# Will this change to a Trainium2 kernel pass its check?

The kernel runs 3 model parts in a row (internlm, longf, tinymoe) on the 8 cores of one Trainium2 chip. It is written with Tile and Bass and kept as a source tree under src/, which a build step joins into one file. The check builds it, runs it in the instruction-level simulator with the race detector on, and compares the outputs with a reference. The source before the change passes.

## The change

~~~diff
--- a/src/common/program.py
+++ b/src/common/program.py
@@ -11,12 +11,11 @@
         self.marks = Marks(tc)
         self.stream = Stream(tc, self.marks)
         self.flips = Banks(self.arena, [0, 1])
-        self.spread = Banks(self.arena, [2, 3, 4, 5])
         self.pairs = Banks(self.arena, [2, 3])
         self.wide = Banks(self.arena, [2, 3, 4, 5], width=2)
         self.turns = Banks(self.arena, [5, 4])
         self.mixes = Banks(self.arena, [5])
-        self.heads = Banks(self.arena, [6, 7])
+        self.heads = Banks(self.arena, [7, 6])
         self.parts = Banks(self.arena, [4, 5])
         self.far = Banks(self.arena, [6, 7])
         self.near = Banks(self.arena, [2, 3])
--- a/src/internlm/attention.py
+++ b/src/internlm/attention.py
@@ -5,7 +5,7 @@
 from src.internlm.config import HEAD, QUERIES, SCALE, TILES
 BANK_TILES = 4
 def score(k, plan, i, g):
-    ring = k.pairs if i < BANK_TILES else k.wide
+    ring = (k.pairs if i else k.parts) if i < BANK_TILES else k.wide
     out = ring.take("score", [P, i + 1, P], F32)
     query, keys = plan.qkT[:, i, g, :], plan.qkT[:, :, QUERIES, :]
     for first in range(0, i + 1, BANK_TILES):
@@ -13,21 +13,23 @@
         k.nc.tensor.matmul(out[:, first:last, :], lhsT=query, rhs=keys[:, first:last, :], start=True, stop=last <= i)
     chain(k.nc, out[:, i, :], [(k.consts.ident[:], k.consts.upto[:])], start=False)
     return out
+def score_heads(k, plan, i):
+    plan.scores[i] = [score(k, plan, i, g)[:].rearrange("t j r -> t (j r)") for g in range(QUERIES)]
 def begin_weights(k, plan, i):
-    scores = [score(k, plan, i, g)[:].rearrange("t j r -> t (j r)") for g in range(QUERIES)]
     tiles = plan.weighted[i] = [plan.weights.take() for _ in range(QUERIES)]
     flat = [t[:].rearrange("t j r -> t (j r)")[:, : (i + 1) * P] for t in tiles]
     plan.scored[i] = flat, plan.small.take()[:]
-    exponents(k.nc, flat, scores, SCALE, plan.scored[i][1])
+    exponents(k.nc, flat, plan.scores[i], SCALE, plan.scored[i][1])
 def end_weights(k, plan, i):
     normalize(k.nc, *plan.scored[i])
 def weigh(k, plan, i):
+    score_heads(k, plan, i)
     begin_weights(k, plan, i)
     end_weights(k, plan, i)
-def flip_weights(k, plan, i):
+def flip_weights(k, plan, i, engines=("dve", "act")):
     count = i + 1
     turned = plan.weightsT.take()
-    for g, engine in enumerate(("dve", "act")):
+    for g, engine in enumerate(engines):
         bank = k.turns.take("turn", [P, count, P], BF16)
         flip(k.nc, bank, [plan.weighted[i][g][:, j, :] for j in range(count)], k.consts.ident)
         copy(k.nc, engine, turned[:, :count, g, :], bank[:])
--- a/src/internlm/loads.py
+++ b/src/internlm/loads.py
@@ -13,7 +13,7 @@
         yield Load(tile, tile[:], k.ins[f"internlm_{name}"][rows, :].rearrange("(i p) e -> p i e", p=P))
 def first_loads(k, plan):
     x = [Load(plan.x[i], plan.x[i][:], k.ins["internlm_x"][i * P : (i + 1) * P, :]) for i in range(TILES)]
-    yield Load(plan.gain_row, plan.gain_row[:], k.ins["internlm_g_a"][:].unsqueeze(0), "scalar")
+    yield Load(plan.gain_raw, plan.gain_raw[:], k.ins["internlm_g_a"][:].rearrange("(p s) -> p s", s=STEPS), "scalar")
     yield x[0]
     yield from projection_loads(k, plan, 0, (1, 2))
     yield x[1]
--- a/src/internlm/output.py
+++ b/src/internlm/output.py
@@ -11,9 +11,9 @@
     bank = banks.take("share", [P, columns.stop - columns.start], F32)
     chain(k.nc, bank[:], [(plan.mixed[i][:, g, :], plan.w_o[:, g, columns]) for g in range(QUERIES)])
     return bank[:]
-def near_part(k, link, plan, i):
+def near_part(k, link, plan, i, engines=("act", "dve")):
     part = plan.near_part.take()
-    for columns, engine in zip(HALVES, ("act", "dve")):
+    for columns, engine in zip(HALVES, engines):
         copy(k.nc, engine, part[:, columns], share(k, k.parts, plan, i, columns))
     rows.scatter(link, plan.near_parts[i][:], part[:])
 def near_sum(k, link, plan, i):
@@ -33,7 +33,7 @@
     part = part[:] if i == 0 else part[:, :, FAR]
     for width, first, count, mine in ((FAR_COLUMNS, READ, BANK_OWNERS, FAR), (NEAR_COLUMNS, 0, CORES // 2, FIRST))[: 2 if i == 0 else 1]:
         for owners, columns in by_owners(first, width, count):
-            bank = share(k, k.parts, plan, i, columns)
+            bank = share(k, k.parts if i == 1 else k.far, plan, i, columns)
             copy(k.nc, engines[n % len(engines)], part[:, owners, mine], bank.rearrange("t (s c) -> t s c", c=width))
             n += 1
     link.scatter(plan.far_parts[i][:], part, "R t S c -> S t R c")
--- a/src/internlm/plan.py
+++ b/src/internlm/plan.py
@@ -1,4 +1,4 @@
-from src.common.arena import A, B, C, D, Ring
+from src.common.arena import A, C, D, Ring
 from src.common.memory import GATHERED, WORK, WORK_END, X_OWN, Y_ALL
 from src.common.types import BF16, CORES, F32, P
 from src.internlm.config import (
@@ -41,16 +41,15 @@
         self.y_far = s.take("y_far", [P, PACK], BF16, "crit2-moe")
         self.far = k.nc.dram_tensor("far", [CORES, P, PACK], BF16)
         self.first_xT = a.sbuf("first_xT", [P, STEPS, P], BF16, A + 8192, "attn1-attn2")
-        self.near_part = Ring(a, "near_part", [P, READ], BF16, B + 33_792, 2, "attn1-attn2")
-        self.far_part = Ring(a, "far_part", [P, CORES, BOTH], BF16, B + 25_600, 2, "proj1-attn2")
+        self.near_part = s.ring("near_part", [P, READ], BF16, 2, "attn1-attn2")
+        self.far_part = Ring(a, "far_part", [P, CORES, BOTH], BF16, A + 28_672, 2, "proj1-attn2")
         self.junk = Ring(a, "junk", [P, WIDTH], BF16, A + 24_576, 1, "load-attn1")
-        self.xg = Ring(a, "xg", [P, WIDTH], BF16, A + 28_672, 2, "load-attn1")
-        self.gain = a.sbuf("gain", [P, WIDTH], BF16, B + 25_600, "load-attn1")
-        self.gain_row = a.sbuf("gain_row", [1, WIDTH], BF16, B + 29_696, "load")
         s = k.area(WORK, WORK_END)
         self.angles = [
             [s.take(name, [P, len(part), HEAD // 2], BF16, "load-attn1") for name in ("cos", "sin")] for part in ANGLE_PARTS
         ]
+        self.gain_raw = s.take("gain_raw", [P, STEPS], BF16, "load")
+        self.gain = s.take("gain", [P, STEPS], F32, "load-attn1")
         self.root = s.take("root", [P, TILES], F32, "load-attn1")
         self.mean_square = s.take("mean_square", [P, TILES], F32, "load-attn1")
         self.raw = s.ring("raw", [P, TURNED, HEAD], BF16, 1, "attn1")
@@ -62,8 +61,8 @@
         self.weightsT = s.ring("weightsT", [P, TILES, QUERIES, P], BF16, 1, "attn1")
         self.small = s.ring("small", [P, 4, QUERIES], F32, 4, "attn1")
         self.mix = k.area(X_OWN, Y_ALL).ring("mix", [P, QUERIES, P], BF16, TILES, "attn1-attn2")
-        self.scaled, self.flipped, self.projected, self.raws, self.heads = {}, {}, {}, {}, {}
-        self.scored, self.weighted, self.mixed = {}, {}, {}
+        self.flipped, self.projected, self.raws, self.heads = {}, {}, {}, {}
+        self.scores, self.scored, self.weighted, self.mixed = {}, {}, {}, {}
     def angles_of(self, i):
         part = next(n for n, tiles in enumerate(ANGLE_PARTS) if i in tiles)
         return [t[:, i - ANGLE_PARTS[part][0], :] for t in self.angles[part]]
--- a/src/internlm/tokens.py
+++ b/src/internlm/tokens.py
@@ -2,18 +2,18 @@
 from src.common.evac import copy
 from src.common.norms import inverse_root, mean_square
 from src.common.pe import flip
-from src.common.types import ALU, BF16, F32, P
-from src.internlm.config import EPS, FAR_COLUMNS, NEAR_COLUMNS, READ, STEPS, WIDTH, spot
+from src.common.types import BF16, P
+from src.internlm.config import CHUNKS, EPS, FAR_COLUMNS, NEAR_COLUMNS, READ, STEPS, WIDTH, spot
 HALF = STEPS // 2
-def spread_gain(k, plan):
-    size = WIDTH // 4
-    for n in range(4):
-        columns, bank = slice(n * size, (n + 1) * size), k.spread.take("gain", [P, size], F32)
-        k.nc.tensor.matmul(bank[:], lhsT=k.consts.row(0, 1, P), rhs=plan.gain_row[:, columns], start=True, stop=True)
-        copy(k.nc, ("dve", "act")[n % 2], plan.gain[:, columns], bank[:])
-def scale_tokens(k, plan, i):
-    plan.scaled[i] = plan.xg.take()
-    k.nc.vector.tensor_tensor(plan.scaled[i][:], plan.x[i][:], plan.gain[:], ALU.mult)
+def widen_gain(k, plan):
+    k.nc.vector.tensor_copy(plan.gain[:], plan.gain_raw[:])
+def scale_weights(k, plan, chunk, weights):
+    size = STEPS // CHUNKS
+    for n in range(size):
+        gain = plan.gain[:, chunk * size + n : chunk * size + n + 1]
+        for w in weights:
+            rows = plan.w[chunk][w][:, n, :]
+            k.nc.vector.tensor_scalar_mul(rows, rows, gain)
 def statistics(k, plan, i, core):
     one = slice(i, i + 1)
     mean_square(k.nc, plan.mean_square[:, one], plan.x[i][:], WIDTH, plan.junk.take()[:])
@@ -24,7 +24,7 @@
         k.nc.gpsimd.tensor_copy(mine[:, FAR_COLUMNS:], plan.x[i][:, bass.ds(core * NEAR_COLUMNS, NEAR_COLUMNS)])
 def flip_tokens(k, plan, i):
     xT = plan.flipped[i] = plan.xT.take() if i else plan.first_xT
-    blocks = plan.scaled[i][:].rearrange("t (p s) -> t s p", s=STEPS)
+    blocks = plan.x[i][:].rearrange("t (p s) -> t s p", s=STEPS)
     for half, engine in enumerate(("dve", "act")):
         bank = k.flips.take("flip", [P, HALF, P], BF16)
         flip(k.nc, bank, [blocks[:, half * HALF + s, :] for s in range(HALF)], k.consts.ident)
--- a/src/longf/near.py
+++ b/src/longf/near.py
@@ -34,11 +34,12 @@
     row_stats(k.nc, scratch[:, 12:14], halves, scratch[:, 0:12])
     standardize(k.nc, [out[:, half] for half in HALVES], halves, scratch[:, 12:14], EPS, scratch[:, 14:17], k.consts.half[:count, :])
 def norm_mid(k, plan):
-    norm_rows(k, plan, plan.near_wide[:], plan.near_out)
+    plan.near_mid = plan.near_wide.take()
+    norm_rows(k, plan, plan.near_mid[:], plan.near_out)
 def flip_mid(k, plan):
     for h, engine in enumerate(("act", "dve")):
         bank = k.flips.take("flip", [P, STEPS // 2, NEAR], BF16)
-        flip(k.nc, bank, cut(plan.near_wide[:, HALVES[h]]), k.consts.ident)
+        flip(k.nc, bank, cut(plan.near_mid[:, HALVES[h]]), k.consts.ident)
         for n in range(STEPS // 2):
             s = h * STEPS // 2 + n
             gain, bias = norm_of(plan, "a", s)
@@ -59,10 +60,11 @@
         chain(k.nc, out[h][:, n * P : (n + 1) * P], [(plan.near_midT[:, s, :], k.consts.eighth[:])], start=False, stop=False)
 def lower(k, link, plan):
     pairs = [(plan.near_hidden[:, f, :], plan.w_down[:, f, :]) for f in range(HIDDEN_STEPS)]
+    part = plan.near_wide.take()
     for h, engine in enumerate(("act", "dve")):
         wide_chain(k, plan.near_down, pairs, False, True, [h])
-        copy(k.nc, engine, plan.near_part[:, HALVES[h]], plan.near_down[h][:])
-    rows.scatter(link, plan.near_parts[:], plan.near_part[:])
+        copy(k.nc, engine, part[:, HALVES[h]], plan.near_down[h][:])
+    rows.scatter(link, plan.near_parts[:], part[:])
 def sum_parts(k, link, plan):
     out = half_tiles(k, "near_sum", NEAR_OWN)
     wide_chain(k, out, [(plan.near_owners[:], plan.near_parts[:])], True, True)
--- a/src/longf/plan.py
+++ b/src/longf/plan.py
@@ -27,19 +27,19 @@
         s = k.area(WORK, WORK_END - 1760)
         self.mix = s.take("mix2", [P, TOKENS], BF16, "attn2-ffn2")
         self.mix_all = s.take("mix2_all", [P, CORES, OWN], BF16, "attn2-ffn2")
-        self.near_wide = s.take("near_wide", [NEAR, WIDTH], BF16, "crit2")
         self.scored, self.weighted, self.flipped = {}, {}, {}
     def _near(self, k):
         a = k.arena
         s = k.area(LATE, LATE + 4096)
         self.xT = s.ring("x2T", [P, STEPS, P], BF16, 2, "attn2-crit2")
+        self.last_xT = a.sbuf("last_x2T", [P, STEPS, P], BF16, WORK_END - 3296, "crit2")
         self.near_mix = s.take("near_mix", [P, NEAR], BF16, "attn2-crit2")
         self.near_owners = s.take("near_owners", [NEAR, NEAR_OWN], BF16, "attn2-crit2")
         self.picks = [s.take("pick", [P, NEAR], BF16, "attn2-crit2") for _ in range(2)]
         s = k.area(LATE + 4096, LATE + 8192)
         self.near_hidden = s.take("near_hidden", [P, HIDDEN_STEPS, NEAR], BF16, "crit2")
         self.near_midT = s.take("near_midT", [P, STEPS, NEAR], BF16, "crit2")
-        self.near_part = s.take("near_part", [NEAR, WIDTH], BF16, "crit2")
+        self.near_wide = s.ring("near_wide", [NEAR, WIDTH], BF16, 1, "crit2")
         s = k.area(D + 3520, D + 8192)
         self.near_mix_all = s.take("near_mix_all", [P, CORES, NEAR], BF16, "load-crit2")
         self.near_parts = s.take("near_parts", [NEAR, WIDTH], BF16, "load-crit2")
@@ -60,8 +60,9 @@
         self.y = s.take("y2", [P, HALF], BF16, "ffn2-out")
         s = k.area(WEIGHTS2 + 4608, WEIGHTS2 + 13_824)
         self.part = [s.take("part2", [P, CORES, STEPS // 2, OWN], BF16, "moe") for _ in range(2)]
-        s = k.area(GATHERED + 12_288, GATHERED + 20_480)
+        s = k.area(GATHERED, GATHERED + 6144)
         self.midT_all = s.take("mid2T_all", [P, CORES, STEPS, OWN], BF16, "ffn2")
+        s = k.area(D + 34_816, D + 36_864)
         self.x_own = s.take("x2_own", [P, HALF], BF16, "ffn2")
         self.eighth = s.take("b_down_eighth", [P, STEPS], F32, "ffn2")
         s = k.area(D + 28_672, D + 36_864)
--- a/src/longf/tokens.py
+++ b/src/longf/tokens.py
@@ -5,7 +5,7 @@
 def rows_of(before, j):
     return before.y_near[FIRST_TILE + j][:]
 def flip_tokens(k, plan, before, j):
-    plan.flipped[j] = plan.xT.take()
+    plan.flipped[j] = plan.xT.take() if j < TILES - 1 else plan.last_xT
     bank = k.flips.take("flip", [P, STEPS, P], BF16)
     flip(k.nc, bank, cut(rows_of(before, j)), k.consts.ident)
     copy(k.nc, "act" if j == TILES - 1 else "dve", plan.flipped[j][:], bank[:])
--- a/src/schedule.py
+++ b/src/schedule.py
@@ -60,8 +60,8 @@
             "load_w_o": lambda: self.load(loads1.output_loads(k, p, self.core)),
             "stats": lambda i: tokens1.statistics(k, p, i, self.pool_core),
             "flip": lambda i: tokens1.flip_tokens(k, p, i),
-            "spread_gain": lambda: tokens1.spread_gain(k, p),
-            "scale": lambda i: tokens1.scale_tokens(k, p, i),
+            "widen_gains": lambda: tokens1.widen_gain(k, p),
+            "scale": lambda c, *weights: tokens1.scale_weights(k, p, c, weights),
             "kv": kv,
             "q": q,
             "raise_heads": lambda i: qkv1.scale_heads(k, p, i),
@@ -76,9 +76,10 @@
             "weigh": lambda i: attention1.weigh(k, p, i),
             "begin_weights": lambda i: attention1.begin_weights(k, p, i),
             "end_weights": lambda i: attention1.end_weights(k, p, i),
-            "flip_weights": lambda i: attention1.flip_weights(k, p, i),
+            "flip_weights": lambda i, *engines: attention1.flip_weights(k, p, i, engines or ("dve", "act")),
+            "score": lambda i: attention1.score_heads(k, p, i),
             "mix": lambda i: attention1.mix_values(k, p, i),
-            "near_part": lambda i: output1.near_part(k, self.link, p, i),
+            "near_part": lambda i, *engines: output1.near_part(k, self.link, p, i, engines or ("act", "dve")),
             "near_sum": lambda i: output1.near_sum(k, self.link, p, i),
             "far_part": lambda i, *engines: output1.far_part(k, self.link, p, i, engines or ("act", "dve")),
             "far_sum": lambda i: output1.far_sum(k, p, i),
@@ -88,9 +89,10 @@
         }
     def longf(self):
         k, p = self.k, self.two
+        def own_links():
+            self.connect([t[:] for t in (p.mix_all, p.midT_all, *p.parts)], 4, "own")
         def last_links():
-            arrivals = (p.mix_all, p.midT_all, *p.parts, self.three.parts, self.three.y_all)
-            self.connect([*(t[:] for t in arrivals), self.one.far[:, :, :]], 8, "last")
+            self.connect([p.midT_all[:], self.three.parts[:], self.three.y_all[:], self.one.far[:, :, :]], 4, "last")
         group = attention2.near_group()
         tile = attention2.tile_group
         near_steps = (
@@ -132,7 +134,7 @@
             "flip2": lambda j: tokens2.flip_tokens(k, p, self.one, j),
             "project2": lambda j: qkv2.project(k, p, j),
             "flip_heads2": lambda j: qkv2.flip_heads(k, p, j),
-            "links": last_links,
+            "links": lambda n: (own_links, last_links)[n](),
             "load_heads": lambda: self.load(loads2.head_loads(k, p, self.pool_core)),
             "load_biases": lambda: self.load(loads2.bias_loads(k, p, self.core)),
             "load_rows": lambda: self.load(loads2.row_loads(k, p)),
--- a/src/score.py
+++ b/src/score.py
@@ -7,7 +7,8 @@
     return lambda *numbers, after=None: Step(name, numbers, after)
 stats = step("stats")
 flip = step("flip")
-spread_gain = step("spread_gain")
+widen_gains = step("widen_gains")
+score = step("score")
 scale = step("scale")
 load_w_o = step("load_w_o")
 kv = step("kv")
@@ -71,35 +72,34 @@
 load_lift = step("load_lift")
 load_lower = step("load_lower")
 INTERNLM = (
-    spread_gain(), wake(20), scale(0), flip(0), stats(0), load_w_o(), load_biases(), load_rows(), load_lift(0, 0),
-    kv(0, 0), scale(1), flip(1), stats(1), kv(0, 1), raise_key(), turn_key(), scale(2), load_heads(),
-    kv(1, 0), kv(1, 1), flip_key(), flip(2), stats(2), q(1, 0), q(1, 1), scale(3), raise_heads(1), turn(1), kv(2, 0),
-    flip(3), stats(3), kv(2, 1), flip_heads(1), q(2, 0), begin_weights(1), q(2, 1), raise_heads(2), end_weights(1), turn(2),
-    kv(3, 0), late_consts(), kv(3, 1), flip_weights(1), q(3, 0), flip_heads(2), mix(1), q(3, 1), raise_heads(3), begin_weights(2), turn(3),
-    near_part(1), q(0, 0), flip_heads(3), end_weights(2), begin_weights(3), flip_weights(2), mix(2), q(0, 1), end_weights(3),
-    flip_weights(3), near_part(2), mix(3), wake(5), near_part(3), raise_query(), turn_query(),
+    wake(36), widen_gains(), flip(0), stats(0), scale(0, 1, 2), load_w_o(), load_biases(), load_rows(), load_lift(0, 0),
+    kv(0, 0), flip(1), stats(1), scale(1, 1, 2), kv(0, 1), raise_key(), turn_key(), load_heads(),
+    kv(1, 0), kv(1, 1), flip_key(), flip(2), stats(2), scale(0, 0), q(1, 0), scale(1, 0), q(1, 1), raise_heads(1), turn(1), kv(2, 0),
+    flip(3), stats(3), kv(2, 1), flip_heads(1), q(2, 0), score(1), begin_weights(1), q(2, 1), raise_heads(2), end_weights(1), turn(2),
+    kv(3, 0), late_consts(), near_consts(), kv(3, 1), flip_weights(1), q(3, 0), flip_heads(2), mix(1), q(3, 1), raise_heads(3),
+    score(2), begin_weights(2), turn(3), near_part(1, "act", "act"), q(0, 0), flip_heads(3), end_weights(2), score(3),
+    flip_weights(2, "act", "act"), begin_weights(3), mix(2), q(0, 1), end_weights(3), flip_weights(3), near_part(2), mix(3), wake(5),
+    near_part(3), raise_query(), turn_query(),
 )
 CROSSING = (
-    near_sum(1), near_sum(2), near_sum(3), mark_sent(1), load_lift(0, 1, after=1), load_lift(1, 1), near_consts(),
-    flip2(0), stats(4), project2(0), flip2(1), scale(4), flip_heads2(0), project2(1), flip_heads2(1), flip2(2), project2(2), flip_heads2(2),
+    near_sum(1), flip(4), near_sum(2), near_sum(3), mark_sent(1), load_lift(0, 1, after=1), load_lower(0),
+    stats(4), flip2(0), project2(0), flip2(1), flip_heads2(0), project2(1), flip_heads2(1), flip2(2), project2(2), flip_heads2(2),
 )
 LONGF = (
-    near_attend(0), near_attend(1), near(0), wake(10), near_attend(2), near_attend(3), mark_sent(2), load_lower(1, after=2),
-    flip(4), kv(4, 0), kv(4, 1), flip_rows(), flip_query(),
-    near(1), q(4, 0), q(4, 1), near(2), near(3), near(4), near(5), near(6),
-    raise_heads(4), turn(4), far_part(1), flip_heads(4), far_part(2),
-    near(7), mark_sent(3), load_lift(1, 0, after=3), load_small(),
-    begin_weights(4), far_part(3), end_weights(4), flip_weights(4), weigh(0), mix(4), near_part(4), flip_weights(0), mix(0), widen_gain(),
+    near_attend(0), near_attend(1), near(0), kv(4, 0), near_attend(2), near_attend(3), mark_sent(2), load_lift(1, after=2), load_small(),
+    kv(4, 1), q(4, 0), q(4, 1), flip_rows(), flip_query(), raise_heads(4), score(0), begin_weights(0),
+    near(1), turn(4), end_weights(0), near(2), far_part(1, "act"), near(3), near(4), near(5), near(6),
+    flip_weights(0), flip_heads(4), mix(0), score(4), begin_weights(4),
+    near(7), mark_sent(3), load_lift(2, 1, after=3), load_lift(2, 0), end_weights(4), flip_weights(4), wake(8), mix(4), widen_gain(),
 )
 TINYMOE = (
-    flip3(), near_sum(4), lift(0, 0), far_part(4), lift(0, 1), far_part(0), load_lift(2, 1), lift(0, 2), flip2(3), project2(3), load_lift(2, 0),
-    far_sum(1), far_sum(2), flip_heads2(3), lift(0, 3), weigh2(0), weigh2(1), flip_weights2(0), mix2(0), far_sum(3),
-    flip_weights2(1), mix2(1), lift(1, 0), weigh2(2), far_sum(4), lift(1, 1), flip_weights2(2), mix2(2), weigh2(3), far_sum(0), load_own(), links(),
-    lift(1, 2), flip_weights2(3), mix2(3), own(0), load_lower(0), load_lift(3),
-    load_lower(2), scales(), send_far(), lift(1, 3), factors(), gate(0), gate(1),
-    spread_norm(0), spread_norm(1), lower(0), lift(2, 0), lift(2, 1), own(1), lift(2, 2), lift(2, 3), own(2), mark_sent(6),
-    load_lift(4, after=6), load_lower(3), load_lower(4), gate(2), lower(1), expert(3), own_lift(0), own_lift(1), own_lift(2),
-    own_lower(0), own_lower(1), own_lower(2), own(3), own_lower(3), own_lower(4), own_lower(5), own(4),
-    store_near(1, 2, 3, 4), store_far(), expert(4), own(5), lower(4), finish(0), own(6), own(7), finish(1), finish(2),
+    flip3(), near_part(4), lift(0, 0), scales(), lift(0, 1), far_part(2), factors(), lift(0, 2), lift(0, 3),
+    load_lift(3), near_sum(4), gate(0), weigh2(0), lift(1, 0), flip_weights2(0), far_part(3), lift(1, 1), mix2(0), weigh2(1),
+    lift(1, 2), flip_weights2(1), far_part(4), lift(1, 3), mix2(1), gate(1), flip2(3), far_part(0), load_lower(1), project2(3), lift(2, 0),
+    flip_heads2(3), lift(2, 1), load_own(), links(0), weigh2(2), weigh2(3), lift(2, 2), flip_weights2(2), lift(2, 3), flip_weights2(3),
+    mix2(2), mix2(3), own(0), load_lower(2), gate(2), lower(0), load_lift(4), load_lower(3), far_sum(1), far_sum(2), far_sum(3), spread_norm(0),
+    spread_norm(1), lower(1), far_sum(4), far_sum(0), own(1), lower(2), load_lower(4), own(2), expert(3), own_lift(0), own_lift(1), own_lift(2),
+    own_lower(0), own_lower(1), own_lower(2), own(3), own_lower(3), own_lower(4), own_lower(5), own(4), links(1), send_far(),
+    store_near(1, 2, 3, 4), expert(4), own(5), store_far(), lower(4), finish(0), own(6), own(7), finish(1), finish(2),
 )
 
--- a/src/tinymoe/plan.py
+++ b/src/tinymoe/plan.py
@@ -5,7 +5,7 @@
 MATRIX = 12_288
 PLACES = (
     (B, "load-moe", B + 2 * MATRIX, "crit2-moe"),
-    (A, "crit2-moe", A + 2 * MATRIX, "attn2-moe"),
+    (A, "crit2-moe", A + 2 * MATRIX, "crit2-moe"),
     (C + MATRIX, "ffn2-moe", C, "moe"),
     (B, "moe2", B + 2 * MATRIX, "moe2"),
     (A, "moe2", A + 2 * MATRIX, "moe2"),
@@ -18,7 +18,7 @@
             self.gate.append(a.sbuf("gate", [P, STEPS, HIDDEN], BF16, lift, lift_life))
             self.up.append(a.sbuf("up", [P, STEPS, HIDDEN], BF16, lift + MATRIX, lift_life))
             self.down.append(a.sbuf("down", [P, HIDDEN_STEPS, WIDTH], BF16, lower, lower_life))
-        s = k.area(WORK + 2048, WORK_END - 1760)
+        s = k.area(WORK + 2048, WORK_END - 3296)
         self.gated = s.ring("gated", [P, HIDDEN_STEPS, TOKENS], F32, 2, "moe-moe2")
         self.lifted = s.ring("lifted", [P, HIDDEN_STEPS, TOKENS], F32, 2, "moe-moe2")
         self.hT = s.take("hT", [P, STEPS, TOKENS], BF16, "moe-moe2")
@@ -37,7 +37,7 @@
         self.gain_raw = s.take("gain3", [P, STEPS // 2, 2], BF16, "attn2-moe2")
         self.gain = s.take("gain3_wide", [P, STEPS // 2, 2], F32, "attn2-moe2")
         self.gates = s.take("gates", [TOKENS, EXPERTS], BF16, "attn2-moe2")
-        s = k.area(GATHERED, GATHERED + 10_240)
+        s = k.area(GATHERED + 6144, GATHERED + 20_480)
         self.parts = s.take("parts3", [TOKENS, CORES, COLUMNS], BF16, "ffn2-out")
         self.y_all = s.take("y3_all", [TOKENS, CORES, COLUMNS], BF16, "ffn2-out")
         self.total = s.take("total3", [TOKENS, COLUMNS], BF16, "ffn2-out")
~~~

## Review

Nothing has been printed yet beyond the diff, which moves InternLM gain scaling onto the weights, relocates several tiles, and reorders the score. Which phases and address constants does the arena use, and how does it place tiles and decide overlaps?

~~~text
$ cat -n src/common/arena.py | sed -n '1,80p'
1	from math import prod
2	from src.common.types import BYTES
3	SLOT = 36_864
4	A, B, C, D = (n * SLOT for n in range(4))
5	SMALL = 4 * SLOT
6	END = 212_800
7	BANK = 2048
8	PHASES = ("load", "attn1", "proj1", "attn2", "crit2", "ffn2", "moe", "moe2", "out")
9	def size_of(shape, dtype):
10	    return -(-prod(shape[1:]) * BYTES[dtype] // 32) * 32
11	class Arena:
12	    def __init__(self, tc, stack):
13	        self.pool = stack.enter_context(tc.sbuf_pool(name="arena", bufs=1))
14	        self.banks = stack.enter_context(tc.psum_pool(name="banks", bufs=1))
15	        self.spots = []
16	        self.count = 0
17	    def fresh(self, name):
18	        self.count += 1
19	        return f"{name}_{self.count}"
20	    def claim(self, name, at, size, life):
21	        first, last = (PHASES.index(x) for x in (life.split("-") * 2)[:2])
22	        assert at % 32 == 0 and at + size <= END, (name, at, size)
23	        for other, lo, hi, since, until in self.spots:
24	            clash = at < hi and lo < at + size and first <= until and since <= last
25	            assert not clash, f"{name} and {other} share bytes"
26	        self.spots.append((name, at, at + size, first, last))
27	    def put(self, name, shape, dtype, at):
28	        label = self.fresh(name)
29	        return self.pool.tile(list(shape), dtype, name=label, tag=label, offset=at)
30	    def sbuf(self, name, shape, dtype, at, life):
31	        self.claim(name, at, size_of(shape, dtype), life)
32	        return self.put(name, shape, dtype, at)
33	    def psum(self, name, shape, dtype, bank):
34	        assert bank + -(-prod(shape[1:]) * BYTES[dtype] // BANK) <= 8, name
35	        label = self.fresh(name)
36	        return self.banks.tile(list(shape), dtype, name=label, tag=label, offset=bank * BANK)
37	class Area:
38	    def __init__(self, arena, start, end):
39	        self.arena, self.at, self.end = arena, start, end
40	    def _room(self, name, shape, dtype, count=1):
41	        at = self.at
42	        self.at += size_of(shape, dtype) * count
43	        assert self.at <= self.end, f"{name} ends at {self.at}, past {self.end}"
44	        return at
45	    def take(self, name, shape, dtype, life):
46	        return self.arena.sbuf(name, shape, dtype, self._room(name, shape, dtype), life)
47	    def ring(self, name, shape, dtype, count, life):
48	        return Ring(self.arena, name, shape, dtype, self._room(name, shape, dtype, count), count, life)
49	class Banks:
50	    def __init__(self, arena, banks, width=1):
51	        self.arena, self.places, self.turn = arena, banks[::width], 0
52	    def take(self, name, shape, dtype):
53	        bank = self.places[self.turn % len(self.places)]
54	        self.turn += 1
55	        return self.arena.psum(name, shape, dtype, bank)
56	class Ring:
57	    def __init__(self, arena, name, shape, dtype, at, count, life):
58	        self.arena, self.name, self.shape, self.dtype, self.at, self.count, self.turn = arena, name, list(shape), dtype, at, count, 0
59	        self.size = size_of(shape, dtype)
60	        arena.claim(name, at, self.size * count, life)
61	    def take(self):
62	        at = self.at + self.size * (self.turn % self.count)
63	        self.turn += 1
64	        return self.arena.put(self.name, self.shape, self.dtype, at)
~~~

For SBUF, the arena asserts that no two claims (a tile or a whole ring) with overlapping declared phases share bytes; psum makes no claim and checks only that the tile ends within the 8 banks. Banks takes every width-th bank in turn; a placed tile gets an explicit offset. In which order are steps issued, and how does src/schedule.py drive the score?

~~~text
$ cat -n src/schedule.py | sed -n '1,80p'
1	from contextlib import ExitStack
2	from src import score
3	from src.common.exchange import exchange
4	from src.common.pe import keep_warm
5	from src.common.program import Program
6	from src.common.types import ENGINE, F32, P
7	from src.internlm import attention as attention1
8	from src.internlm import loads as loads1
9	from src.internlm import output as output1
10	from src.internlm import qkv as qkv1
11	from src.internlm import tokens as tokens1
12	from src.internlm.plan import Plan as Plan1
13	from src.longf import attention as attention2
14	from src.longf import loads as loads2
15	from src.longf import near, own
16	from src.longf import params as params2
17	from src.longf import qkv as qkv2
18	from src.longf import tokens as tokens2
19	from src.longf.plan import Plan as Plan2
20	from src.tinymoe import experts as experts3
21	from src.tinymoe import loads as loads3
22	from src.tinymoe import output as output3
23	from src.tinymoe import tokens as tokens3
24	from src.tinymoe.pipeline import Pipeline
25	from src.tinymoe.plan import Plan as Plan3
26	LATER_SENDS = 8
27	class Schedule:
28	    def __init__(self, k):
29	        self.k = k
30	        self.one, self.two, self.three = Plan1(k), Plan2(k), Plan3(k)
31	        self.links = ExitStack()
32	        self.link = self.mark = None
33	        self.steps = self.internlm() | self.longf() | self.tinymoe()
34	    def connect(self, outs, sends, stream=None, spare=0):
35	        self.links.close()
36	        self.link = self.links.enter_context(exchange(self.k.tc, outs, sends, stream, spare))
37	    def play(self, steps):
38	        for step in steps:
39	            self.mark = step.after
40	            self.steps[step.name](*step.numbers)
41	    def load(self, loads):
42	        self.k.stream.load(loads, self.mark)
43	    def begin(self):
44	        self.load(loads1.first_loads(self.k, self.one))
45	        self.core, self.pool_core = self.k.nc.sync.partition_id(), self.k.nc.gpsimd.partition_id()
46	        one, two = self.one, self.two
47	        arrivals = (*one.near_parts.values(), *one.y_near.values(), *one.far_parts, two.near_mix_all, two.near_parts, two.near_out_rows)
48	        self.connect([t[:] for t in arrivals], len(arrivals), spare=LATER_SENDS)
49	    def internlm(self):
50	        k, p = self.k, self.one
51	        def kv(i, c):
52	            if c == 0:
53	                qkv1.open_bank(k, p, i)
54	            qkv1.project(k, p, i, c, (1, 2), c == 0, (i, c) == (0, 1))
55	        def q(i, c):
56	            if (i, c) == (0, 0):
57	                qkv1.open_bank(k, p, i)
58	            qkv1.project(k, p, i, c, (0,), (i, c) == (0, 0), c == 1)
59	        return {
60	            "load_w_o": lambda: self.load(loads1.output_loads(k, p, self.core)),
61	            "stats": lambda i: tokens1.statistics(k, p, i, self.pool_core),
62	            "flip": lambda i: tokens1.flip_tokens(k, p, i),
63	            "spread_gain": lambda: tokens1.spread_gain(k, p),
64	            "scale": lambda i: tokens1.scale_tokens(k, p, i),
65	            "kv": kv,
66	            "q": q,
67	            "raise_heads": lambda i: qkv1.scale_heads(k, p, i),
68	            "raise_key": lambda: qkv1.scale_heads(k, p, 0, qkv1.KEY),
69	            "raise_query": lambda: qkv1.scale_heads(k, p, 0, qkv1.QUERY),
70	            "turn": lambda i: qkv1.turn_heads(k, p, i),
71	            "turn_key": lambda: qkv1.turn_heads(k, p, 0, qkv1.KEY),
72	            "turn_query": lambda: qkv1.turn_heads(k, p, 0, qkv1.QUERY),
73	            "flip_key": lambda: qkv1.flip_heads(k, p, 0, qkv1.KEY),
74	            "flip_query": lambda: qkv1.flip_heads(k, p, 0, qkv1.QUERY),
75	            "flip_heads": lambda i: qkv1.flip_heads(k, p, i),
76	            "weigh": lambda i: attention1.weigh(k, p, i),
77	            "begin_weights": lambda i: attention1.begin_weights(k, p, i),
78	            "end_weights": lambda i: attention1.end_weights(k, p, i),
79	            "flip_weights": lambda i: attention1.flip_weights(k, p, i),
80	            "mix": lambda i: attention1.mix_values(k, p, i),
~~~

The end of the step list and the entry point lie past line 160 of src/schedule.py, and the lines so far did not show them. In which order are the INTERNLM, CROSSING, LONGF and TINYMOE parts played?

~~~text
$ cat -n src/schedule.py | sed -n '160,215p'
160	        def lower(x):
161	            if x == 0:
162	                self.sums = experts3.output_banks(k)
163	            experts3.lower(k, p, x, hidden[x], self.sums)
164	        last_steps = (
165	            lambda: (output3.partial(k, p, self.sums), output3.scatter(self.link, p)),
166	            lambda: output3.finish(k, self.link, p),
167	            lambda: self.link.collect(
168	                [self.two.landed, p.landed],
169	                lambda: (own.store_output(k, self.two), output3.store(k, p)),
170	                ENGINE.SP,
171	                ENGINE.Activation,
172	            ),
173	        )
174	        return {
175	            "load_small": lambda: self.load(loads3.small_loads(k, p)),
176	            "load_lift": lambda x, *which: self.load(loads3.lift_loads(k, p, x, which or (0, 1))),
177	            "load_lower": lambda x: self.load(loads3.lower_loads(k, p, x)),
178	            "widen_gain": lambda: k.nc.scalar.copy(p.gain[:], p.gain_raw[:]),
179	            "flip3": lambda: tokens3.flip_tokens(k, p, self.two),
180	            "scales": lambda: tokens3.scales(k, p),
181	            "factors": lambda: tokens3.factors(k, p),
182	            "lift": lift,
183	            "gate": gate,
184	            "lower": lower,
185	            "expert": step,
186	            "finish": lambda n: last_steps[n](),
187	        }
188	def run(tc, ins, outs, stack):
189	    with tc.manual_schedule():
190	        s = Schedule(Program(tc, ins, outs, stack))
191	        s.begin()
192	        for steps in (score.INTERNLM, score.CROSSING, score.LONGF, score.TINYMOE):
193	            s.play(steps)
194	        s.links.close()
~~~

src/schedule.py line 193 plays the four parts in order. The arena asserts on declared phases, and its lines do not show what happens at run time when a new tile takes old bytes. Which doc page says how offset tiles on shared bytes are ordered?

~~~text
$ grep -rnE 'offset=N|`offset`|offset=|tc\.collective|manual_schedule' docs
(library or docs, not printed)
~~~

The docs grep led to the section on tile offsets in 02-tile.md. Which accesses of overlapping offset tiles are ordered, refused or left to the caller?

~~~text
$ cat -n docs/trainium-docs/programming-models/02-tile.md | sed -n '46,92p'
(library or docs, not printed)
~~~

02-tile.md on tiles placed with offset=: such a tile gets its first write only after whatever was written before it in the same place has been used for the last time. To be checked here: PSUM banks of score(0), far_part, lift. Who takes each bank?

~~~text
$ grep -rnE '(flips|spread|pairs|wide|turns|mixes|heads|parts|far|near|banks|trio|ring|Banks?)\.take\(|= Banks\(|psum\(|k\.(far|parts|heads|pairs|near|wide)\b' src
src/tinymoe/tokens.py:10:        bank, mine = k.flips.take("flip", [P, SOURCE_STEPS // 2, TOKENS], BF16), range(b, SOURCE_STEPS, 2)
src/tinymoe/experts.py:41:    return [k.arena.psum("down3", [TOKENS, BANK_COLUMNS], F32, bank) for bank in (1, 6, 7)][: WIDTH // BANK_COLUMNS]
src/schedule.py:127:            "wake": lambda n: keep_warm(k.nc, k.flips.take("warm", [P, P], F32)[:], k.consts.ident[:], n),
src/schedule.py:128:            "warm": lambda n, bank=0: keep_warm(k.nc, k.arena.psum("warm", [P, 512], F32, bank)[:], p.w_o[:, 0, 0:512], 2 * n),
src/internlm/tokens.py:11:        columns, bank = slice(n * size, (n + 1) * size), k.spread.take("gain", [P, size], F32)
src/internlm/tokens.py:29:        bank = k.flips.take("flip", [P, HALF, P], BF16)
src/internlm/output.py:11:    bank = banks.take("share", [P, columns.stop - columns.start], F32)
src/internlm/output.py:17:        copy(k.nc, engine, part[:, columns], share(k, k.parts, plan, i, columns))
src/internlm/output.py:22:        bank = k.flips.take("sums", [ROWS, READ // 2], F32)
src/internlm/output.py:36:            bank = share(k, k.parts, plan, i, columns)
src/internlm/attention.py:8:    ring = k.pairs if i < BANK_TILES else k.wide
src/internlm/attention.py:9:    out = ring.take("score", [P, i + 1, P], F32)
src/internlm/attention.py:31:        bank = k.turns.take("turn", [P, count, P], BF16)
src/internlm/attention.py:36:    out = k.mixes.take("mix", [HEAD, QUERIES, P], F32)
src/internlm/qkv.py:11:    plan.projected[i] = k.heads.take("qkv", [P, QKV], F32)
src/internlm/qkv.py:42:    bank = k.flips.take("flip", [P, len(heads), P], BF16)
src/common/arena.py:33:    def psum(self, name, shape, dtype, bank):
src/common/arena.py:55:        return self.arena.psum(name, shape, dtype, bank)
src/common/program.py:13:        self.flips = Banks(self.arena, [0, 1])
src/common/program.py:14:        self.spread = Banks(self.arena, [2, 3, 4, 5])
src/common/program.py:15:        self.pairs = Banks(self.arena, [2, 3])
src/common/program.py:16:        self.wide = Banks(self.arena, [2, 3, 4, 5], width=2)
src/common/program.py:17:        self.turns = Banks(self.arena, [5, 4])
src/common/program.py:18:        self.mixes = Banks(self.arena, [5])
src/common/program.py:19:        self.heads = Banks(self.arena, [6, 7])
src/common/program.py:20:        self.parts = Banks(self.arena, [4, 5])
src/common/program.py:21:        self.far = Banks(self.arena, [6, 7])
src/common/program.py:22:        self.near = Banks(self.arena, [2, 3])
src/common/program.py:23:        self.scores = Banks(self.arena, [4, 5, 0, 1, 0, 1, 0, 1, 0, 1])
src/common/program.py:24:        self.sums = Banks(self.arena, [6, 7])
src/common/program.py:25:        self.lifts = Banks(self.arena, [2, 3, 4, 5])
src/common/program.py:26:        self.lone = Banks(self.arena, [0])
src/common/program.py:27:        self.own = Banks(self.arena, [0, 4, 5])
src/longf/params.py:8:    bank = k.flips.take("flip", [P, BLOCKS, 8], BF16)
src/longf/tokens.py:9:    bank = k.flips.take("flip", [P, STEPS, P], BF16)
src/longf/near.py:21:    return [k.near.take(name, [count, HALF], F32) for _ in range(2)]
src/longf/near.py:40:        bank = k.flips.take("flip", [P, STEPS // 2, NEAR], BF16)
src/longf/attention.py:44:        bank = k.flips.take("flip", [P, len(group.keys), group.count], BF16)
src/longf/qkv.py:12:    bank = k.flips.take("flip", [P, 2, P], BF16)
~~~

The grep put flip tiles on banks 0 and 1, score on 2 to 5, share on 4 and 5 (with the diff also on 6 and 7), lifts on 2 to 5 and down3 on 1, 6, 7. How does src/tinymoe/experts.py use the lift and down3 banks?

~~~text
$ cat -n src/tinymoe/experts.py | sed -n '1,60p'
1	from src.common.pe import chain
2	from src.common.types import ALU, F32, FN, P
3	from src.tinymoe.config import BANK_COLUMNS, EXPERTS, HIDDEN_STEPS, SOURCE_WIDTH, STEPS, TOKENS, WIDTH
4	def lift_banks(k, count=2):
5	    return [k.lifts.take("lift", [P, HIDDEN_STEPS, TOKENS], F32) for _ in range(count)]
6	def lift_matrix(k, plan, w, bank, steps):
7	    for f in steps:
8	        last = chain(k.nc, bank[:, f, :], [(w[:, s, f * P : (f + 1) * P], plan.hT[:, s, :]) for s in range(STEPS)])
9	    return last
10	def lift(k, plan, x, quarter, sums):
11	    which, half = divmod(quarter, 2)
12	    if half == 0:
13	        sums += lift_banks(k, 1)
14	    lift_matrix(k, plan, (plan.gate, plan.up)[which][x], sums[which], (2 * half, 2 * half + 1))
15	def gate(k, plan, x, sums):
16	    nc = k.nc
17	    gated, lifted, hidden = plan.gated.take(), plan.lifted.take(), plan.hidden.take()
18	    wide = [P, HIDDEN_STEPS, TOKENS]
19	    nc.vector.tensor_tensor(gated[:], sums[0][:], plan.root[:].unsqueeze(1).to_broadcast(wide), ALU.mult)
20	    nc.scalar.activation(gated[:], gated[:], FN.Silu)
21	    nc.vector.tensor_tensor(lifted[:], sums[1][:], plan.factor[:, x, :].unsqueeze(1).to_broadcast(wide), ALU.mult)
22	    nc.vector.tensor_tensor(hidden[:], gated[:], lifted[:], ALU.mult)
23	    return hidden
24	def lower(k, plan, x, hidden, sums):
25	    if x == EXPERTS - 1:
26	        for c, bank in enumerate(sums):
27	            residual(k, plan, c, bank)
28	    for c, bank in enumerate(sums):
29	        for f in range(HIDDEN_STEPS):
30	            columns = plan.down[x][:, f, c * BANK_COLUMNS : (c + 1) * BANK_COLUMNS]
31	            first, last = (x, f) == (0, 0), (x, f) == (EXPERTS - 1, HIDDEN_STEPS - 1)
32	            end = k.nc.tensor.matmul(bank[:], lhsT=hidden[:, f, :], rhs=columns, start=first, stop=last, skip_group_check=True)
33	    return end
34	def residual(k, plan, c, bank):
35	    for at in range(0, BANK_COLUMNS, 2 * P):
36	        s = (c * BANK_COLUMNS + at) // (2 * P) % (SOURCE_WIDTH // (2 * P))
37	        for b in range(2):
38	            out = bank[:, at + b : at + 2 * P : 2]
39	            k.nc.tensor.matmul(out, lhsT=plan.yT[:, 2 * s + b, :], rhs=k.consts.eighth[:], start=False, stop=False, skip_group_check=True)
40	def output_banks(k):
41	    return [k.arena.psum("down3", [TOKENS, BANK_COLUMNS], F32, bank) for bank in (1, 6, 7)][: WIDTH // BANK_COLUMNS]
~~~

The new score calls lower(2) before expert(3), the old one never names lower(2). What does pipeline.step lower itself?

~~~text
$ cat -n src/tinymoe/pipeline.py | sed -n '1,60p'
1	from src.common.types import ALU, FN, P
2	from src.tinymoe.config import HIDDEN_STEPS, TOKENS
3	from src.tinymoe.experts import lift_banks, lift_matrix, lower
4	WIDE = [P, HIDDEN_STEPS, TOKENS]
5	class Pipeline:
6	    def __init__(self, tc):
7	        self.lifted, self.scaled, self.opened, self.closed, self.lowered = (
8	            tc.alloc_semaphore(f"expert_{name}") for name in ("lifted", "scaled", "opened", "closed", "lowered")
9	        )
10	    def step(self, k, plan, x, before, sums):
11	        nc = k.nc
12	        banks, gated, lifted, hidden = lift_banks(k), plan.gated.take(), plan.lifted.take(), plan.hidden.take()
13	        matrices = (plan.gate[x], plan.up[x])
14	        done = {
15	            (self.lifted, 2): list(matrices),
16	            (self.scaled, 2): [*banks, plan.root, plan.factor],
17	            (self.opened, 1): [],
18	            (self.closed, 1): [gated, lifted, hidden],
19	            (self.lowered, 1): [plan.down[x - 1], before, *sums, plan.hT],
20	        }
21	        with k.tc.tile_critical(name=f"expert_{x}", done=done):
22	            for w, bank in zip(matrices, banks):
23	                lift_matrix(k, plan, w, bank, range(HIDDEN_STEPS)).then_inc(self.lifted, 1)
24	            lower(k, plan, x - 1, before, sums).then_inc(self.lowered, 1)
25	            self._open(nc, plan, x, banks, gated, lifted, hidden)
26	        return hidden
27	    def _open(self, nc, plan, x, banks, gated, lifted, hidden):
28	        root, factor = (t.unsqueeze(1).to_broadcast(WIDE) for t in (plan.root[:], plan.factor[:, x, :]))
29	        nc.vector.wait_ge(self.lifted, 1)
30	        nc.vector.tensor_tensor(gated[:], banks[0][:], root, ALU.mult).then_inc(self.scaled, 1)
31	        nc.scalar.wait_ge(self.scaled, 1)
32	        nc.scalar.activation(gated[:], gated[:], FN.Silu).then_inc(self.opened, 1)
33	        nc.vector.wait_ge(self.lifted, 2)
34	        nc.vector.tensor_tensor(lifted[:], banks[1][:], factor, ALU.mult).then_inc(self.scaled, 1)
35	        nc.vector.wait_ge(self.scaled, 2)
36	        nc.vector.wait_ge(self.opened, 1)
37	        nc.vector.tensor_tensor(hidden[:], gated[:], lifted[:], ALU.mult).then_inc(self.closed, 1)
~~~

pipeline.py line 24 lowers x - 1 inside the step, so expert(3) lowers expert 2, and the new score also names lower(2): with experts.py line 32 accumulating, expert 2 would count twice. The bank grep's pattern missed sums, scores and lone; which steps take these? The InternLM weights and gain match if loads use (p s); do they?

~~~text
$ grep -rnE '\.(lone|own|sums|scores|flips|lifts|turns|mixes)\.take|near_wide|near_part\b|gain_row|scaled\[|plan\.w\[|xg|\.spread\b|Load\(tile' src
src/tinymoe/tokens.py:10:        bank, mine = k.flips.take("flip", [P, SOURCE_STEPS // 2, TOKENS], BF16), range(b, SOURCE_STEPS, 2)
src/tinymoe/tokens.py:21:    total = k.sums.take("squares", [TOKENS, 1], F32)
src/tinymoe/tokens.py:32:    root = k.sums.take("root", [P, TOKENS], F32)
src/tinymoe/tokens.py:35:    factor = k.sums.take("factor", [P, EXPERTS, TOKENS], F32)
src/tinymoe/experts.py:5:    return [k.lifts.take("lift", [P, HIDDEN_STEPS, TOKENS], F32) for _ in range(count)]
src/tinymoe/loads.py:11:        yield Load(tile, out[:, rows, :], src[:, rows, :])
src/score.py:29:near_part = step("near_part")
src/score.py:79:    near_part(1), q(0, 0), flip_heads(3), end_weights(2), begin_weights(3), flip_weights(2), mix(2), q(0, 1), end_weights(3),
src/score.py:80:    flip_weights(3), near_part(2), mix(3), wake(5), near_part(3), raise_query(), turn_query(),
src/score.py:92:    begin_weights(4), far_part(3), end_weights(4), flip_weights(4), weigh(0), mix(4), near_part(4), flip_weights(0), mix(0), widen_gain(),
src/schedule.py:81:            "near_part": lambda i: output1.near_part(k, self.link, p, i),
src/schedule.py:127:            "wake": lambda n: keep_warm(k.nc, k.flips.take("warm", [P, P], F32)[:], k.consts.ident[:], n),
src/internlm/tokens.py:11:        columns, bank = slice(n * size, (n + 1) * size), k.spread.take("gain", [P, size], F32)
src/internlm/tokens.py:12:        k.nc.tensor.matmul(bank[:], lhsT=k.consts.row(0, 1, P), rhs=plan.gain_row[:, columns], start=True, stop=True)
src/internlm/tokens.py:15:    plan.scaled[i] = plan.xg.take()
src/internlm/tokens.py:16:    k.nc.vector.tensor_tensor(plan.scaled[i][:], plan.x[i][:], plan.gain[:], ALU.mult)
src/internlm/tokens.py:27:    blocks = plan.scaled[i][:].rearrange("t (p s) -> t s p", s=STEPS)
src/internlm/tokens.py:29:        bank = k.flips.take("flip", [P, HALF, P], BF16)
src/internlm/output.py:14:def near_part(k, link, plan, i):
src/internlm/output.py:15:    part = plan.near_part.take()
src/internlm/output.py:22:        bank = k.flips.take("sums", [ROWS, READ // 2], F32)
src/internlm/plan.py:44:        self.near_part = Ring(a, "near_part", [P, READ], BF16, B + 33_792, 2, "attn1-attn2")
src/internlm/plan.py:47:        self.xg = Ring(a, "xg", [P, WIDTH], BF16, A + 28_672, 2, "load-attn1")
src/internlm/plan.py:49:        self.gain_row = a.sbuf("gain_row", [1, WIDTH], BF16, B + 29_696, "load")
src/internlm/attention.py:31:        bank = k.turns.take("turn", [P, count, P], BF16)
src/internlm/attention.py:36:    out = k.mixes.take("mix", [HEAD, QUERIES, P], F32)
src/internlm/loads.py:8:        tile, src = plan.w[c][w], k.ins[f"internlm_{WEIGHTS[w][0]}"][:, :].rearrange("(p s) n -> p s n", s=STEPS)
src/internlm/loads.py:9:        yield Load(tile, tile[:], src[:, c * size : (c + 1) * size, :])
src/internlm/loads.py:13:        yield Load(tile, tile[:], k.ins[f"internlm_{name}"][rows, :].rearrange("(i p) e -> p i e", p=P))
src/internlm/loads.py:16:    yield Load(plan.gain_row, plan.gain_row[:], k.ins["internlm_g_a"][:].unsqueeze(0), "scalar")
src/internlm/qkv.py:17:            rhs = plan.w[chunk][w][:, n, :]
src/internlm/qkv.py:42:    bank = k.flips.take("flip", [P, len(heads), P], BF16)
src/common/program.py:14:        self.spread = Banks(self.arena, [2, 3, 4, 5])
src/longf/params.py:8:    bank = k.flips.take("flip", [P, BLOCKS, 8], BF16)
src/longf/tokens.py:9:    bank = k.flips.take("flip", [P, STEPS, P], BF16)
src/longf/near.py:37:    norm_rows(k, plan, plan.near_wide[:], plan.near_out)
src/longf/near.py:40:        bank = k.flips.take("flip", [P, STEPS // 2, NEAR], BF16)
src/longf/near.py:41:        flip(k.nc, bank, cut(plan.near_wide[:, HALVES[h]]), k.consts.ident)
src/longf/near.py:47:    bank = k.sums.take("near_hidden", [P, HIDDEN_STEPS, NEAR], F32)
src/longf/near.py:64:        copy(k.nc, engine, plan.near_part[:, HALVES[h]], plan.near_down[h][:])
(55 lines in all)
~~~

The old score itself was seen as removed lines of the diff. What in src/score.py lies around TINYMOE, to confirm that the old score names lower(0), lower(1) and lower(4) and leaves 2 and 3 to the pipeline?

~~~text
$ cat -n src/score.py | sed -n '40,106p'
40	flip_heads2 = step("flip_heads2")
41	links = step("links")
42	load_own = step("load_own")
43	weigh2 = step("weigh2")
44	flip_weights2 = step("flip_weights2")
45	mix2 = step("mix2")
46	near_attend = step("near_attend")
47	near = step("near")
48	own = step("own")
49	own_lift = step("own_lift")
50	own_lower = step("own_lower")
51	spread_norm = step("spread_norm")
52	mark = step("mark")
53	mark_sent = step("mark_sent")
54	hold_sends = step("hold_sends")
55	wake = step("wake")
56	warm = step("warm")
57	load_heads = step("load_heads")
58	load_biases = step("load_biases")
59	load_rows = step("load_rows")
60	load_small = step("load_small")
61	flip_rows = step("flip_rows")
62	scales = step("scales")
63	widen_gain = step("widen_gain")
64	flip3 = step("flip3")
65	factors = step("factors")
66	lift = step("lift")
67	gate = step("gate")
68	lower = step("lower")
69	expert = step("expert")
70	finish = step("finish")
71	load_lift = step("load_lift")
72	load_lower = step("load_lower")
73	INTERNLM = (
74	    spread_gain(), wake(20), scale(0), flip(0), stats(0), load_w_o(), load_biases(), load_rows(), load_lift(0, 0),
75	    kv(0, 0), scale(1), flip(1), stats(1), kv(0, 1), raise_key(), turn_key(), scale(2), load_heads(),
76	    kv(1, 0), kv(1, 1), flip_key(), flip(2), stats(2), q(1, 0), q(1, 1), scale(3), raise_heads(1), turn(1), kv(2, 0),
77	    flip(3), stats(3), kv(2, 1), flip_heads(1), q(2, 0), begin_weights(1), q(2, 1), raise_heads(2), end_weights(1), turn(2),
78	    kv(3, 0), late_consts(), kv(3, 1), flip_weights(1), q(3, 0), flip_heads(2), mix(1), q(3, 1), raise_heads(3), begin_weights(2), turn(3),
79	    near_part(1), q(0, 0), flip_heads(3), end_weights(2), begin_weights(3), flip_weights(2), mix(2), q(0, 1), end_weights(3),
80	    flip_weights(3), near_part(2), mix(3), wake(5), near_part(3), raise_query(), turn_query(),
81	)
82	CROSSING = (
83	    near_sum(1), near_sum(2), near_sum(3), mark_sent(1), load_lift(0, 1, after=1), load_lift(1, 1), near_consts(),
84	    flip2(0), stats(4), project2(0), flip2(1), scale(4), flip_heads2(0), project2(1), flip_heads2(1), flip2(2), project2(2), flip_heads2(2),
85	)
86	LONGF = (
87	    near_attend(0), near_attend(1), near(0), wake(10), near_attend(2), near_attend(3), mark_sent(2), load_lower(1, after=2),
88	    flip(4), kv(4, 0), kv(4, 1), flip_rows(), flip_query(),
89	    near(1), q(4, 0), q(4, 1), near(2), near(3), near(4), near(5), near(6),
90	    raise_heads(4), turn(4), far_part(1), flip_heads(4), far_part(2),
91	    near(7), mark_sent(3), load_lift(1, 0, after=3), load_small(),
92	    begin_weights(4), far_part(3), end_weights(4), flip_weights(4), weigh(0), mix(4), near_part(4), flip_weights(0), mix(0), widen_gain(),
93	)
94	TINYMOE = (
95	    flip3(), near_sum(4), lift(0, 0), far_part(4), lift(0, 1), far_part(0), load_lift(2, 1), lift(0, 2), flip2(3), project2(3), load_lift(2, 0),
96	    far_sum(1), far_sum(2), flip_heads2(3), lift(0, 3), weigh2(0), weigh2(1), flip_weights2(0), mix2(0), far_sum(3),
97	    flip_weights2(1), mix2(1), lift(1, 0), weigh2(2), far_sum(4), lift(1, 1), flip_weights2(2), mix2(2), weigh2(3), far_sum(0), load_own(), links(),
98	    lift(1, 2), flip_weights2(3), mix2(3), own(0), load_lower(0), load_lift(3),
99	    load_lower(2), scales(), send_far(), lift(1, 3), factors(), gate(0), gate(1),
100	    spread_norm(0), spread_norm(1), lower(0), lift(2, 0), lift(2, 1), own(1), lift(2, 2), lift(2, 3), own(2), mark_sent(6),
101	    load_lift(4, after=6), load_lower(3), load_lower(4), gate(2), lower(1), expert(3), own_lift(0), own_lift(1), own_lift(2),
102	    own_lower(0), own_lower(1), own_lower(2), own(3), own_lower(3), own_lower(4), own_lower(5), own(4),
103	    store_near(1, 2, 3, 4), store_far(), expert(4), own(5), lower(4), finish(0), own(6), own(7), finish(1), finish(2),
104	)
~~~

The printed score lines 94 to 104 name lower(0), lower(1) and lower(4) alone in TINYMOE, so experts 2 and 3 came from expert(3) and expert(4). Which banks do src/longf steps take after lower(0)?

~~~text
$ grep -rnE 'k\.(lone|own|sums|scores|near|lifts|arena)\b|k\.flips|^def (spread_norm|project|score_heads|mix_values|lift|lower|add|finish|scatter_parts|gather_mid)' src/longf
src/longf/params.py:8:    bank = k.flips.take("flip", [P, BLOCKS, 8], BF16)
src/longf/tokens.py:9:    bank = k.flips.take("flip", [P, STEPS, P], BF16)
src/longf/near.py:21:    return [k.near.take(name, [count, HALF], F32) for _ in range(2)]
src/longf/near.py:40:        bank = k.flips.take("flip", [P, STEPS // 2, NEAR], BF16)
src/longf/near.py:46:def lift(k, plan):
src/longf/near.py:47:    bank = k.sums.take("near_hidden", [P, HIDDEN_STEPS, NEAR], F32)
src/longf/near.py:60:def lower(k, link, plan):
src/longf/plan.py:7:        a = k.arena
src/longf/plan.py:33:        a = k.arena
src/longf/own.py:9:def project(k, plan):
src/longf/own.py:10:    out = k.lone.take("out2", [P, HALF], F32)
src/longf/own.py:18:def gather_mid(k, link, plan):
src/longf/own.py:19:    bank = k.lone.take("flip", [P, BLOCKS, P], BF16)
src/longf/own.py:27:def spread_norm(k, plan, n):
src/longf/own.py:28:    out = k.sums.take("spread", [P, HALF], F32)
src/longf/own.py:33:def lift(k, plan, f):
src/longf/own.py:34:    bank = k.own.take("hidden2", [P, TOKENS], F32)
src/longf/own.py:37:def lower(k, plan, s):
src/longf/own.py:38:    bank = k.own.take("down2", [P, TOKENS], F32)
src/longf/own.py:46:def scatter_parts(link, plan, h):
src/longf/own.py:48:def add(k, plan):
src/longf/own.py:52:def finish(k, plan):
src/longf/own.py:53:    bank = k.lone.take("rows", [P, BLOCKS, P], F32)
src/longf/attention.py:23:    out = k.scores.take("score2", [group.count, width], F32)
src/longf/attention.py:32:def score_heads(k, plan, group):
src/longf/attention.py:44:        bank = k.flips.take("flip", [P, len(group.keys), group.count], BF16)
src/longf/attention.py:50:def mix_values(k, plan, group, out):
src/longf/attention.py:51:    sums = k.sums.take("mix2", [P, group.count], F32)
src/longf/qkv.py:6:def project(k, plan, j):
src/longf/qkv.py:7:    out = k.sums.take("qkv2", [P, QKV], F32)
src/longf/qkv.py:12:    bank = k.flips.take("flip", [P, 2, P], BF16)
~~~

No line of src/longf/own.py beyond the grep was shown, so the engine that writes spread stays unread. The grep and experts.py line 41 put spread and down3 on the same banks across an accumulation that lasts to finish(0). Does the build find the cycle?

## Verdict

1. The new score plays lower(0) before spread_norm(0) and spread_norm(1), then lower(1). The old score, lines 99 to 103, played both spread_norm steps before lower(0).
2. schedule.py line 162 opens down3 at lower(0); experts.py line 41 puts it on banks 1, 6 and 7, and lines 28 to 32 accumulate there until lower(4). schedule.py line 165 reads it at finish(0).
3. own.py line 28 takes spread from k.sums, which program.py line 24 puts on banks 6 and 7. By 02-tile.md, the first write of a tile placed with offset= is held back until a tile written before it in the same place has been used for the last time. The write of spread therefore waits for finish(0), which needs lower(1) to lower(4). These stand later in manual order, likely on the same tensor queue. This cycle weighs most: deadlock at the build.
4. Second fault: pipeline.py line 24 lowers expert 2 inside expert(3), and the new score also names lower(2). Expert 2 would count twice, likely wrong values, if the kernel ran.
5. Closed: lift banks 2 to 5 avoid k.far's 6 and 7; the internlm weights and gain share the (p s) layout.
6. Open: the engine that writes spread.

Forecast: deadlock.

## The check

~~~text
tile_stack_internlm_longf_tinymoe.py: 40 modules, 1563 lines
E   concourse.bass_interp.DeadlockException: Deadlock detected!
E   Tile spread_364_2197 (needed by I-2198, InstMatmult from src/common/pe.py:6) is waiting for a slot of tag 'spread_364' (without tag= or offset=, a tile's tag is its name) of pool 'banks' (bufs=1); live tiles on the bytes of that tag's free slots: down3_363_2154.
E   Tile down_101_211 (needed by I-3857, InstRemoteWaitInc from src/common/stream.py:19) is waiting for a slot of tag 'down_101' (without tag= or offset=, a tile's tag is its name) of pool 'arena' (bufs=1); live tiles on the bytes of that tag's free slots: down_92_202.
E   If tiles on the same bytes must be live at the same time, give one of them other bytes, for example with offset= or a larger ring window.
Core 0 deadlocked waiting for tile slot spread_364_2197 (space=PSUM, bytes=262144, tag=Some("spread_364_banks_100")) in I-2198
Core 0 deadlocked waiting for tile slot down_101_211 (space=SB, bytes=1572864, tag=Some("down_101_arena_97")) in I-3857
(cores stuck: [0]; every core's waits and its program are in check.log)
1 failed
~~~

## Finding the cause

The build stopped on spread_364 waiting for down3_363 in banks, and on down_101 waiting for down_92 in arena. What further lines in check.log tell about the two stuck tiles, their instructions and the engines' queues?

~~~text
$ grep -rnE 'down3_363|spread_364|down_101|down_92|I-2198\b|I-3857\b' check.log
2:Core 0, ins I-2199, InstMatmult from src/common/pe.py:6 deadlocked waiting for instruction I-2198, InstMatmult from src/common/pe.py:6 to start in instruction I-2199
3:Core 0, ins I-2200, InstTensorCopy from src/common/evac.py:4 deadlocked waiting for instruction I-2198, InstMatmult from src/common/pe.py:6 to complete in instruction I-2200
106:Core 0, ins I-3858, InstNoOp from src/common/stream.py:19 deadlocked waiting for instruction I-3857, InstRemoteWaitInc from src/common/stream.py:19 to start in instruction I-3858
107:Core 0, ins I-2268, BassTileCriticalSection from src/common/stream.py:19 deadlocked waiting for instruction I-3857, InstRemoteWaitInc from src/common/stream.py:19 to start in instruction I-2268
109:Core 0, ins I-2271, InstRemoteWaitInc from src/common/stream.py:19 deadlocked waiting for instruction I-3857, InstRemoteWaitInc from src/common/stream.py:19 to complete in instruction I-2271
1547:Core 0, ins I-3655, BassTilePoolBoundary (release boundary of pool banks) from src/main.py:10 deadlocked waiting for instruction I-2198, InstMatmult from src/common/pe.py:6 to complete in instruction I-3655
1638:Core 0, ins I-3656, BassTilePoolBoundary (release boundary of pool arena) from src/main.py:10 deadlocked waiting for instruction I-3857, InstRemoteWaitInc from src/common/stream.py:19 to complete in instruction I-3656
2581:Core 0, ins I-3656, BassTilePoolBoundary (release boundary of pool arena) from src/main.py:10 deadlocked waiting for instruction I-2198, InstMatmult from src/common/pe.py:6 to complete in instruction I-3656
2633:Core 0, ins I-3908, BassTileRelease from test_sim_stack_internlm_longf_tinymoe.py::865 deadlocked waiting for instruction I-2198, InstMatmult from src/common/pe.py:6 to complete in instruction I-3908
2979:Core 0, ins I-3962, BassTileRelease from test_sim_stack_internlm_longf_tinymoe.py::865 deadlocked waiting for instruction I-2198, InstMatmult from src/common/pe.py:6 to complete in instruction I-3962
4030:Core 0, ins I-4271, BassTileRelease from test_sim_stack_internlm_longf_tinymoe.py::865 deadlocked waiting for instruction I-2198, InstMatmult from src/common/pe.py:6 to complete in instruction I-4271
4120:Core 0 deadlocked waiting for tile slot spread_364_2197 (space=PSUM, bytes=262144, tag=Some("spread_364_banks_100")) in instruction I-2198
4121:Core 0 deadlocked waiting for tile slot down_101_211 (space=SB, bytes=1572864, tag=Some("down_101_arena_97")) in instruction I-3857
5234:I-1935:  SP DMACopy out=[sym_ap(down_92_202)] in=[sym_ap(tinymoe_w_down)] queue=qSPDynamicHW mode=Copy oob_is_err=True cce_op=AluOpType.bypass single_packet=False ant_dge_precooked=True  update:S[stream_5]+=16 layer=timed_kernel
[cut]
~~~

The message names pe.py line 6 as the matmul that needs spread_364, which answers the engine question left open; spread's readers are still unread. What does own.spread_norm compute, and which tiles does it read and keep?

~~~text
$ cat -n src/longf/own.py | sed -n '6,60p'
6	from src.longf.params import norm_of, up_bias
7	BLOCKS = HALF // P
8	LAST = ("g_m", "b_m")
9	def project(k, plan):
10	    out = k.lone.take("out2", [P, HALF], F32)
11	    k.nc.tensor.matmul(out[:], lhsT=k.consts.ident[:], rhs=plan.x_own[:], start=True, stop=False, skip_group_check=True)
12	    pairs = [(k.consts.row(ROW_O, ROWS, OWN), plan.rows[:]), *((plan.mix_all[:, r, :], plan.w_o[:, r, :]) for r in range(WORKERS))]
13	    for n, (lhsT, w) in enumerate(pairs):
14	        for h in range(2):
15	            columns, last = w[:, h * HALF : (h + 1) * HALF], n == len(pairs) - 1
16	            k.nc.tensor.matmul(out[h * OWN : (h + 1) * OWN, :], lhsT=lhsT, rhs=columns, start=False, stop=last, skip_group_check=True)
17	    standardize_pairs(k.nc, plan.wide[:], out[:], EPS, plan.scratch.take(), k.consts.half[:])
18	def gather_mid(k, link, plan):
19	    bank = k.lone.take("flip", [P, BLOCKS, P], BF16)
20	    flip(k.nc, bank, cut(plan.wide[:]), k.consts.ident)
21	    for s in range(STEPS):
22	        h, b = divmod(s, BLOCKS)
23	        gain, bias = norm_of(plan, "a", s)
24	        scale_and_shift(k.nc, ("dve", "act")[h], plan.midT[:, s, :], bank[:, b, h * OWN : (h + 1) * OWN], gain, bias)
25	    link.gather(plan.midT_all[:], plan.midT[:], "R p s t -> S p R s t")
26	    k.nc.vector.tensor_single_scalar(plan.eighth[:], plan.params[:, 0:STEPS, ROW_DOWN], 1.0 / CORES, ALU.mult)
27	def spread_norm(k, plan, n):
28	    out = k.sums.take("spread", [P, HALF], F32)
29	    for h in range(2):
30	        row = k.consts.row(ROW_NORMS + NORMS.index(LAST[n]), ROWS, OWN)
31	        chain(k.nc, out[h * OWN : (h + 1) * OWN, :], [(row, plan.rows[:, h * HALF : (h + 1) * HALF])])
32	    copy(k.nc, "act", plan.norms[:, n, :], out[:])
33	def lift(k, plan, f):
34	    bank = k.own.take("hidden2", [P, TOKENS], F32)
35	    chain(k.nc, bank[:], [(plan.w_up[:, s, f * P : (f + 1) * P], plan.midT_all[:, :, s, :]) for s in range(STEPS)])
36	    k.nc.scalar.activation(plan.hidden[:, f, :], bank[:], FN.Gelu_apprx_tanh, bias=up_bias(plan, f))
37	def lower(k, plan, s):
38	    bank = k.own.take("down2", [P, TOKENS], F32)
39	    chain(k.nc, bank[:], [(plan.w_down[:, f, s * P : (s + 1) * P], plan.hidden[:, f, :]) for f in range(HIDDEN_STEPS)])
40	    sums, bias = bank[:].rearrange("p (r t) -> p r t", t=OWN), plan.eighth[:, s : s + 1]
41	    part = plan.part[s // BLOCKS][:, :, s % BLOCKS, :]
42	    if s % 2:
43	        k.nc.scalar.activation(part, sums, FN.Identity, bias=bias)
44	    else:
45	        k.nc.vector.tensor_scalar_add(part, sums, bias)
46	def scatter_parts(link, plan, h):
47	    link.scatter(plan.parts[h][:], plan.part[h][:].rearrange("p r s t -> p r (s t)"), "R p S c -> S p R c")
48	def add(k, plan):
49	    for h in range(2):
50	        out = plan.total[:, h * BLOCKS : (h + 1) * BLOCKS, :].rearrange("p s t -> p (s t)")
51	        add_parts(k.nc, out, plan.parts[h][:])
52	def finish(k, plan):
53	    bank = k.lone.take("rows", [P, BLOCKS, P], F32)
54	    for s in range(STEPS):
55	        h, b = divmod(s, BLOCKS)
56	        pairs = [(t[:, s, :], k.consts.ident[:]) for t in (plan.midT, plan.total)]
57	        chain(k.nc, bank[h * OWN : (h + 1) * OWN, b, :], pairs)
58	    standardize_pairs(k.nc, plan.wide[:], bank[:].rearrange("p b c -> p (b c)"), EPS, plan.scratch.take(), k.consts.half[:])
59	    for out, op, n in ((plan.wide, ALU.mult, 0), (plan.y, ALU.add, 1)):
60	        k.nc.vector.tensor_tensor(out[:], plan.wide[:], plan.norms[:, n, :], op)
~~~

The order after the change decides a patch, and src/ now holds it. Where in the TINYMOE part of src/score.py do lower, gate, spread_norm, load_lower and expert stand?

~~~text
$ cat -n src/score.py | sed -n '74,106p'
74	INTERNLM = (
75	    wake(36), widen_gains(), flip(0), stats(0), scale(0, 1, 2), load_w_o(), load_biases(), load_rows(), load_lift(0, 0),
76	    kv(0, 0), flip(1), stats(1), scale(1, 1, 2), kv(0, 1), raise_key(), turn_key(), load_heads(),
77	    kv(1, 0), kv(1, 1), flip_key(), flip(2), stats(2), scale(0, 0), q(1, 0), scale(1, 0), q(1, 1), raise_heads(1), turn(1), kv(2, 0),
78	    flip(3), stats(3), kv(2, 1), flip_heads(1), q(2, 0), score(1), begin_weights(1), q(2, 1), raise_heads(2), end_weights(1), turn(2),
79	    kv(3, 0), late_consts(), near_consts(), kv(3, 1), flip_weights(1), q(3, 0), flip_heads(2), mix(1), q(3, 1), raise_heads(3),
80	    score(2), begin_weights(2), turn(3), near_part(1, "act", "act"), q(0, 0), flip_heads(3), end_weights(2), score(3),
81	    flip_weights(2, "act", "act"), begin_weights(3), mix(2), q(0, 1), end_weights(3), flip_weights(3), near_part(2), mix(3), wake(5),
82	    near_part(3), raise_query(), turn_query(),
83	)
84	CROSSING = (
85	    near_sum(1), flip(4), near_sum(2), near_sum(3), mark_sent(1), load_lift(0, 1, after=1), load_lower(0),
86	    stats(4), flip2(0), project2(0), flip2(1), flip_heads2(0), project2(1), flip_heads2(1), flip2(2), project2(2), flip_heads2(2),
87	)
88	LONGF = (
89	    near_attend(0), near_attend(1), near(0), kv(4, 0), near_attend(2), near_attend(3), mark_sent(2), load_lift(1, after=2), load_small(),
90	    kv(4, 1), q(4, 0), q(4, 1), flip_rows(), flip_query(), raise_heads(4), score(0), begin_weights(0),
91	    near(1), turn(4), end_weights(0), near(2), far_part(1, "act"), near(3), near(4), near(5), near(6),
92	    flip_weights(0), flip_heads(4), mix(0), score(4), begin_weights(4),
93	    near(7), mark_sent(3), load_lift(2, 1, after=3), load_lift(2, 0), end_weights(4), flip_weights(4), wake(8), mix(4), widen_gain(),
94	)
95	TINYMOE = (
96	    flip3(), near_part(4), lift(0, 0), scales(), lift(0, 1), far_part(2), factors(), lift(0, 2), lift(0, 3),
97	    load_lift(3), near_sum(4), gate(0), weigh2(0), lift(1, 0), flip_weights2(0), far_part(3), lift(1, 1), mix2(0), weigh2(1),
98	    lift(1, 2), flip_weights2(1), far_part(4), lift(1, 3), mix2(1), gate(1), flip2(3), far_part(0), load_lower(1), project2(3), lift(2, 0),
99	    flip_heads2(3), lift(2, 1), load_own(), links(0), weigh2(2), weigh2(3), lift(2, 2), flip_weights2(2), lift(2, 3), flip_weights2(3),
100	    mix2(2), mix2(3), own(0), load_lower(2), gate(2), lower(0), load_lift(4), load_lower(3), far_sum(1), far_sum(2), far_sum(3), spread_norm(0),
101	    spread_norm(1), lower(1), far_sum(4), far_sum(0), own(1), lower(2), load_lower(4), own(2), expert(3), own_lift(0), own_lift(1), own_lift(2),
102	    own_lower(0), own_lower(1), own_lower(2), own(3), own_lower(3), own_lower(4), own_lower(5), own(4), links(1), send_far(),
103	    store_near(1, 2, 3, 4), expert(4), own(5), store_far(), lower(4), finish(0), own(6), own(7), finish(1), finish(2),
104	)
~~~

pe.py's matmul I-2198 waits for down3_363, which lower(1), the experts and lower(4) still write later in the score; own.py lines 29 to 32 show spread copied to norms by ACT at once. What holds down_92 against down_101, and are I-2155 to I-2166, which follow the down3 tile numbered 2154, started or pending?

~~~text
$ grep -rnE 'I-21(5[3-9]|6[0-9])\b|releases? (of )?down|_92_202.*[Rr]elease|BassTileRelease.*(I-2166|I-2163|I-2162)' check.log
5242:I-2169:  SP DMACopy out=[sym_ap(gate_99_209)] in=[sym_ap(tinymoe_w_gate)] queue=qSPDynamicHW mode=Copy oob_is_err=True cce_op=AluOpType.bypass single_packet=False ant_dge_precooked=True  update:S[stream_9]+=16 layer=timed_kernel
5243:I-2170:  SP DMACopy no_sync_deps=[I-2169] out=[sym_ap(gate_99_209)] in=[sym_ap(tinymoe_w_gate)] queue=qSPDynamicHW mode=Copy oob_is_err=True cce_op=AluOpType.bypass single_packet=False ant_dge_precooked=True  update:S[stream_10]+=16 layer=timed_kernel
~~~

The grep printed no wait of I-2155 to I-2166; in check.log, I-3857 blocks the section I-2268. Which instructions wait on that load?

~~~text
$ cat -n check.log | sed -n '98,126p'
98	Core 0, ins I-2260, InstMatmult from src/tinymoe/experts.py:32 deadlocked waiting for instruction I-2259, InstMatmult from src/tinymoe/experts.py:32 to start in instruction I-2260
99	Core 0, ins I-2261, InstMatmult from src/tinymoe/experts.py:32 deadlocked waiting for instruction I-2260, InstMatmult from src/tinymoe/experts.py:32 to start in instruction I-2261
100	Core 0, ins I-2262, InstMatmult from src/tinymoe/experts.py:32 deadlocked waiting for instruction I-2261, InstMatmult from src/tinymoe/experts.py:32 to start in instruction I-2262
101	Core 0, ins I-2263, InstMatmult from src/tinymoe/experts.py:32 deadlocked waiting for instruction I-2262, InstMatmult from src/tinymoe/experts.py:32 to start in instruction I-2263
102	Core 0, ins I-2263, InstMatmult from src/tinymoe/experts.py:32 deadlocked waiting for instruction I-2216, InstMatmult from src/tinymoe/experts.py:32 to start in instruction I-2263
103	Core 0, ins I-2264, InstMatmult from src/tinymoe/experts.py:32 deadlocked waiting for instruction I-2263, InstMatmult from src/tinymoe/experts.py:32 to start in instruction I-2264
104	Core 0, ins I-2265, InstMatmult from src/tinymoe/experts.py:32 deadlocked waiting for instruction I-2264, InstMatmult from src/tinymoe/experts.py:32 to start in instruction I-2265
105	Core 0, ins I-2266, InstMatmult from src/tinymoe/experts.py:32 deadlocked waiting for instruction I-2265, InstMatmult from src/tinymoe/experts.py:32 to start in instruction I-2266
106	Core 0, ins I-3858, InstNoOp from src/common/stream.py:19 deadlocked waiting for instruction I-3857, InstRemoteWaitInc from src/common/stream.py:19 to start in instruction I-3858
107	Core 0, ins I-2268, BassTileCriticalSection from src/common/stream.py:19 deadlocked waiting for instruction I-3857, InstRemoteWaitInc from src/common/stream.py:19 to start in instruction I-2268
108	Core 0, ins I-2268, BassTileCriticalSection from src/common/stream.py:19 deadlocked waiting for instruction I-3858, InstNoOp from src/common/stream.py:19 to start in instruction I-2268
109	Core 0, ins I-2271, InstRemoteWaitInc from src/common/stream.py:19 deadlocked waiting for instruction I-3857, InstRemoteWaitInc from src/common/stream.py:19 to complete in instruction I-2271
110	Core 0, ins I-2271, InstRemoteWaitInc from src/common/stream.py:19 deadlocked waiting for instruction I-2268, BassTileCriticalSection from src/common/stream.py:19 to start in instruction I-2271
111	Core 0, ins I-2272, InstRemoteWaitInc from src/common/stream.py:19 deadlocked waiting for instruction I-2271, InstRemoteWaitInc from src/common/stream.py:19 to complete in instruction I-2272
112	Core 0, ins I-2272, InstRemoteWaitInc from src/common/stream.py:19 deadlocked waiting for instruction I-2268, BassTileCriticalSection from src/common/stream.py:19 to start in instruction I-2272
[cut]
~~~

check.log lines 107 and 108 show load section I-2268 waiting for I-3857 and I-3858, not for a matmul. gate_99, loaded at I-2169 by load_lift(4), makes down_101 likely expert 4's tile and down_92 expert 1's, which lower(1) reads after spread_norm, so down_101's wait likely follows from the stuck spread matmul. Does the build order, and do the outputs match, once spread_norm precedes lower(0) and expert 2 is lowered once?

The message names spread_364, needed by matmul I-2198 of pe.py line 6, waiting for down3_363 on the same PSUM bytes. own.py line 28 takes spread from k.sums on banks 6 and 7. experts.py line 41 puts down3 on 1, 6 and 7. In the changed score, line 100 plays lower(0) before spread_norm(0), so down3 is open. Its last use lies behind lower(1), both experts and lower(4), up to finish(0) on line 103. These matmuls follow spread on the tensor queue, so the waits close a cycle. down_101 is likely a consequence, as lower(1), the likely reader of down_92, stands behind spread. The same slide of the lower steps also added lower(2) on line 101, although pipeline.py line 24 lowers expert 2 inside expert(3).

~~~diff
--- a/src/score.py
+++ b/src/score.py
@@ -97,8 +97,8 @@
     load_lift(3), near_sum(4), gate(0), weigh2(0), lift(1, 0), flip_weights2(0), far_part(3), lift(1, 1), mix2(0), weigh2(1),
     lift(1, 2), flip_weights2(1), far_part(4), lift(1, 3), mix2(1), gate(1), flip2(3), far_part(0), load_lower(1), project2(3), lift(2, 0),
     flip_heads2(3), lift(2, 1), load_own(), links(0), weigh2(2), weigh2(3), lift(2, 2), flip_weights2(2), lift(2, 3), flip_weights2(3),
-    mix2(2), mix2(3), own(0), load_lower(2), gate(2), lower(0), load_lift(4), load_lower(3), far_sum(1), far_sum(2), far_sum(3), spread_norm(0),
-    spread_norm(1), lower(1), far_sum(4), far_sum(0), own(1), lower(2), load_lower(4), own(2), expert(3), own_lift(0), own_lift(1), own_lift(2),
+    mix2(2), mix2(3), own(0), load_lower(2), gate(2), spread_norm(0), spread_norm(1), lower(0), load_lift(4), load_lower(3), far_sum(1), far_sum(2),
+    far_sum(3), lower(1), far_sum(4), far_sum(0), own(1), load_lower(4), own(2), expert(3), own_lift(0), own_lift(1), own_lift(2),
     own_lower(0), own_lower(1), own_lower(2), own(3), own_lower(3), own_lower(4), own_lower(5), own(4), links(1), send_far(),
     store_near(1, 2, 3, 4), expert(4), own(5), store_far(), lower(4), finish(0), own(6), own(7), finish(1), finish(2),
 )
~~~

The build likely orders the kernel, since both spread tiles are copied out of banks 6 and 7 before down3 opens there. Each expert is then lowered once, and the outputs likely match the reference. The risk left is a race around the two later links or the early load_lift(2), which no lines read so far exclude.

~~~text
tile_stack_internlm_longf_tinymoe.py: 40 modules, 1563 lines
Relative error of output 0 in the simulator: 4.060e-03
Relative error of output 1 in the simulator: 7.092e-03
Relative error of output 2 in the simulator: 7.997e-03
1 passed
~~~

## Why

In src/score.py the change played lower(0) before spread_norm(0) and spread_norm(1). lower(0) opens down3 on PSUM banks 1, 6 and 7; matmuls accumulate there until lower(4), and finish(0) reads it. spread comes from k.sums, banks 6 and 7. By 02-tile.md, the first write to a tile placed with offset= is held until tiles written before it on those bytes have been used for the last time. The build stopped accordingly: matmul I-2198 needed spread_364 while down3_363 was live on its bytes. The patch moved both spread_norm steps before lower(0) and removed lower(2). That version passed; the runs do not isolate the two edits.

In the source before the change and in the passing version, both spread_norm steps preceded lower(0); with them between lower(0) and lower(1), the build deadlocked.

Read before the verdict: src/common/arena.py:1-80, src/schedule.py:1-80, src/schedule.py:160-215, docs/trainium-docs/programming-models/02-tile.md:46-92, src/tinymoe/experts.py:1-60, src/tinymoe/pipeline.py:1-60, src/score.py:40-106.
